# Will this change to a Trainium2 kernel pass its check?

The kernel runs 3 model parts in a row (bertl, olmo1, exaone) on the 8 cores of one Trainium2 chip. It is written with Tile and Bass and kept as a source tree under src/, which a build step joins into one file. The check builds it, runs it in the instruction-level simulator with the race detector on, and compares the outputs with a reference. The source before the change passes.

## The change

~~~diff
--- a/src/bertl/ffn.py
+++ b/src/bertl/ffn.py
@@ -1,26 +1,31 @@
 from src.bertl.config import A, B, CHUNKS
 from src.common.base import ACT, P
 from src.common.order import end
-def up(k, name):
+def up(k, name, chunk):
     nc, t, g = k.nc, k.t, A if name == "A" else B
     made, done = k.pe[0], k.ac[0]
     hid, n, blocks = t[f"b_hid{name}"], 8 * g.tok, g.width // P
-    tiles = [[(q * blocks + b, f"b_xg{chunk}", (b % 2) * P + q * g.tok) for b in range(2 * i, 2 * i + 2) for q in range(g.parts)] for i, chunk in enumerate(CHUNKS[name])]
-    order = [(j, x) for x in tiles[0] for j in range(4)] if len(tiles) > 1 else []
-    order += [(j, x) for j in range(4) for x in tiles[-1]]
-    left = [8] * 4
-    with k.section(f"b_up{name}") as ends:
-        for i, (j, (kt, xg, at)) in enumerate(order):
-            ins = nc.tensor.matmul(k.bank[j][:, 0:n], t["b_wup"][:, kt, j::4], t[xg][:, :, at : at + g.tok], start=left[j] == 8, stop=left[j] == 1)
-            left[j] -= 1
-            if name == "A" and not i:
-                k.pe[1].up(ins)
-            if not left[j]:
+    xg, last = t[f"b_xg{name}{chunk}"], chunk == len(CHUNKS[name]) - 1
+    tiles = [(q * blocks + 2 * chunk + b, b * P + q * g.tok) for b in range(2) for q in range(g.parts)]
+    def step(j, i):
+        kt, at = tiles[i]
+        return nc.tensor.matmul(k.bank[j][:, 0:n], t["b_wup"][:, kt, j::4], xg[:, :, at : at + g.tok], start=not chunk and not i, stop=last and i == len(tiles) - 1)
+    with k.section(f"b_up{name}{chunk}") as ends:
+        if last:
+            for j in range(4):
+                for i in range(len(tiles)):
+                    ins = step(j, i)
                 made.up(ins)
                 nc.scalar.wait_ge(made.sem, j + 1)
                 done.up(nc.scalar.activation(hid[:, j, :], k.bank[j][:, 0:n], ACT.Gelu_apprx_tanh, bias=t["b_bup"][:, j : j + 1], scale=1.0))
-        end(ends, made, *(t[f"b_xg{chunk}"] for chunk in CHUNKS[name]), t["b_wup"])
-        end(ends, done, hid, t["b_bup"], *k.bank[0:4])
+            end(ends, done, hid, t["b_bup"], *k.bank[0:4])
+        else:
+            made.up(step(0, 0))
+            for i, j in [(i, j) for i in range(len(tiles)) for j in range(4)][1:]:
+                ins = step(j, i)
+            made.up(ins)
+            end(ends, made, *k.bank[0:4])
+        end(ends, made, xg, t["b_wup"])
 def down(k, name):
     nc, t, g = k.nc, k.t, A if name == "A" else B
     made, by_ve, by_ac = k.pe[1], k.ve[0], k.ac[1]
--- a/src/bertl/out.py
+++ b/src/bertl/out.py
@@ -2,25 +2,28 @@
 from src.common import rows, vectors
 from src.common.order import end
 BANKS = {"A": (0, 1, 2, 7), "B": (6, 4, 5)}
-def project(k):
+def residual(k):
     nc, t, made = k.nc, k.t, k.pe[0]
-    with k.section("b_project") as ends:
+    with k.section("b_residual") as ends:
         for name, g in GROUPS:
             bank, own = k.bank[BANKS[name][0]], slice(0, 64) if name == "A" else slice(64, 96)
             for q in range(g.parts):
                 nc.tensor.matmul(bank[q * g.tok : (q + 1) * g.tok, 0 : g.width], t["ident"][own, own], t["b_xo"][own, q * g.width : (q + 1) * g.width], start=True, stop=False, skip_group_check=True)
-            vectors.add(k, bank, t[f"b_vec{name}"][:, VECTORS.index("b_o"), :], g.parts, g.width)
+            made.up(vectors.add(k, bank, t[f"b_vec{name}"][:, VECTORS.index("b_o"), :], g.parts, g.width))
+            end(ends, made, bank, t[f"b_vec{name}"], t[f"sel{g.parts}"])
+        end(ends, made, t["b_xo"], t["ident"])
+def project(k):
+    nc, t, made = k.nc, k.t, k.pe[0]
+    with k.section("b_project") as ends:
         for name, g in GROUPS:
             col = 0 if name == "A" else 64
             bank = k.bank[BANKS[name][0]]
             for r in range(8):
                 for q in range(g.parts):
                     ins = nc.tensor.matmul(bank[q * g.tok : (q + 1) * g.tok, 0 : g.width], t["b_got"][:, r, col : col + g.tok], t[f"b_wo{r // 2}"][:, r % 2, q * g.width : (q + 1) * g.width], start=False, stop=r == 7, skip_group_check=True)
-                if not r and name == "A":
-                    k.pe[1].up(ins)
             made.up(ins)
-            end(ends, made, bank, t[f"b_vec{name}"], t[f"sel{g.parts}"])
-        end(ends, made, t["b_got"], t["b_xo"], t["ident"], *(t[f"b_wo{i}"] for i in range(4)))
+            end(ends, made, bank)
+        end(ends, made, t["b_got"], *(t[f"b_wo{i}"] for i in range(4)))
 def spread(k, names):
     jobs = [(k.t[f"b_{v}{n}"], k.t[f"b_vec{n}"], k.t[f"b_vec{n}"][:, VECTORS.index(v), :], g.parts) for v in names for n, g in GROUPS]
     vectors.spread(k, "b_spread" + names[0], jobs, (4, 5))
--- a/src/olmo1/close.py
+++ b/src/olmo1/close.py
@@ -2,20 +2,20 @@
 from src.common.order import after, end
 def target(k, name, half):
     return k.t[f"o_allB{half}"][:, 0, :] if name == "B" else k.t["o_y1A"][:]
-def run(k, name, half):
+def run(k, name, halves):
     nc, t = k.nc, k.t
     pe, ve = k.pe[3], k.ve[3]
-    bank, src = k.bank[7 if name == "A" else 4], t[f"o_yg{half}"][:].rearrange("p r (b c) -> p r b c", c=32)
-    part = slice(64 * half, 64 * half + 64)
-    with k.section(f"o_close{name}{half}") as ends:
+    bank = k.bank[7 if name == "A" else 4]
+    src = [t[f"o_yg{h}"][:].rearrange("p r (b c) -> p r b c", c=32) for h in range(2)]
+    part = slice(64 * halves[0], 64 * halves[-1] + 64)
+    with k.section(f"o_close{name}{halves[0]}") as ends:
         for b in range(4):
             for r in range(8):
-                for q in range(2):
-                    to = bank[64 * half + q * 32 : 64 * half + q * 32 + 32, b * P : (b + 1) * P]
-                    ins = nc.tensor.matmul(to, src[:, r, 4 * q + b, :], t["ident"][:], start=r == 0, stop=r == 7)
+                for q in range(2 * halves[0], 2 * halves[-1] + 2):
+                    ins = nc.tensor.matmul(bank[q * 32 : q * 32 + 32, b * P : (b + 1) * P], src[q // 2][:, r, (4 * q + b) % 8, :], t["ident"][:], start=r == 0, stop=r == 7)
         pe.up(ins)
         after(nc.vector, pe)
-        ve.up(nc.vector.tensor_tensor(target(k, name, half)[part, :], bank[part, :], t[f"o_x1{name}"][part, :], ALU.add))
-        end(ends, pe, t[f"o_yg{half}"], t["ident"])
-        end(ends, ve, t[f"o_allB{half}" if name == "B" else "o_y1A"], bank, t[f"o_x1{name}"])
+        ve.up(nc.vector.tensor_tensor(target(k, name, halves[0])[part, :], bank[part, :], t[f"o_x1{name}"][part, :], ALU.add))
+        end(ends, pe, *(t[f"o_yg{h}"] for h in halves), t["ident"])
+        end(ends, ve, t[f"o_allB{halves[0]}" if name == "B" else "o_y1A"], bank, t[f"o_x1{name}"])
 
--- a/src/olmo1/ffn.py
+++ b/src/olmo1/ffn.py
@@ -10,15 +10,18 @@
         for i in range(8):
             ins = step(k, name, n, j, bank, chunk, i)
     return ins
+def gates_begin(k, name):
+    made = k.pe[1]
+    with k.section(f"o_gates{name}0") as ends:
+        made.up(step(k, name, "g", 0, k.bank[0], 0, 0))
+        for i, j in [(i, j) for i in range(8) for j in range(4)][1:]:
+            ins = step(k, name, "g", j, k.bank[j], 0, i)
+        made.up(ins)
+        end(ends, made, *(k.t[f"o_wg{i}"] for i in range(0, 8, 2)), k.t[f"o_hg{name}0"], *k.bank[0:4])
 def gates(k, name):
     nc, t = k.nc, k.t
     made, acted = k.pe[0], k.ac[0]
-    with k.section(f"o_gates{name}") as ends:
-        for i in range(8):
-            for j in range(4):
-                ins = step(k, name, "g", j, k.bank[j], 0, i)
-                if not i and not j:
-                    k.pe[1].up(ins)
+    with k.section(f"o_gates{name}1") as ends:
         for j in range(8):
             if j >= 4:
                 nc.tensor.wait_ge(acted.sem, j - 3)
--- a/src/olmo1/fold.py
+++ b/src/olmo1/fold.py
@@ -2,7 +2,7 @@
 from src.common.order import end
 def run(k, n):
     nc, t = k.nc, k.t
-    raw, col = t[f"o_raw{n}"], 256 * "qkv".index(n)
+    raw, out = t[f"o_raw{n}"], t[f"o_wf{n}"]
     half, whole = k.ac[2], k.ve[2]
     with k.section(f"o_fold{n}") as ends:
         for u in range(8):
@@ -11,6 +11,6 @@
                 nc.scalar.wait_ge(whole.sem, u - 3)
             half.up(nc.scalar.activation(tmp, raw[:, u, :], ACT.Copy, scale=t["cols"][:, u : u + 1]))
             nc.vector.wait_ge(half.sem, u + 1)
-            whole.up(nc.vector.scalar_tensor_tensor(t["o_wf"][:, u, col : col + 256], raw[:, 8 + u, :], t["cols"][:, 8 + u : 9 + u], tmp, ALU.mult, ALU.add))
-        end(ends, whole, raw, t["o_wf"], t["o_fold"], t["cols"])
+            whole.up(nc.vector.scalar_tensor_tensor(out[:, u, :], raw[:, 8 + u, :], t["cols"][:, 8 + u : 9 + u], tmp, ALU.mult, ALU.add))
+        end(ends, whole, raw, out, t["o_fold"], t["cols"])
 
--- a/src/olmo1/plan.py
+++ b/src/olmo1/plan.py
@@ -3,7 +3,7 @@
 def table():
     raw = (("q", 119, "b_up", "b_close"), ("k", 139, "b_up", "b_close"), ("v", 131, "b_close", "o_enter"))
     rows = [(f"o_raw{n}", at * KB, (P, 16, 256), BF, first, last) for n, at, first, last in raw]
-    rows += [("o_wf", 163 * KB, (P, 8, 768), BF, "b_out", "o_qkv"), ("o_fold", 127 * KB, (P, 4, 256), F32, "b_out", "o_enter")]
+    rows += [*((f"o_wf{n}", (163 + 4 * i) * KB, (P, 8, 256), BF, "b_out", "o_qkv") for i, n in enumerate("qkv")), ("o_fold", 127 * KB, (P, 4, 256), F32, "b_out", "o_enter")]
     rows += [(f"o_cs{i}", (179 + i) * KB, (P, 4, P), BF, "start", "b_flip") for i in range(2)]
     rows += [("vecs", 181 * KB, (48, P), BF, "start", "b_flip"), ("cols", 205 * KB + 512, (P, 48), F32, "b_flip", "end")]
     rows += [("o_cst", 193 * KB, (P, 2, 512), BF, "b_flip", "o_qkv")]
--- a/src/olmo1/qkv.py
+++ b/src/olmo1/qkv.py
@@ -7,7 +7,7 @@
     made, swapped, valued, _ = k.pe
     raw, out_v = k.ac[0], k.ac[1]
     first, turned = k.ve[0], k.ve[1]
-    wf, cst = t["o_wf"], t["o_cst"]
+    cst = t["o_cst"]
     rope = t["o_rope"]
     qbank, sbank, vbank = [k.bank[i] for i in (0, 1, 4, 5)], [k.bank[i] for i in (6, 7)], [k.bank[i] for i in (2, 3)]
     with k.section("o_qkv") as ends:
@@ -15,16 +15,15 @@
             return [(4 * q + 2 * chunk + b, b * 128 + q * 64) for b in range(2) for q in range(2)]
         def project(u, chunk):
             h, n = TURNED[u]
-            col = (0 if n == "q" else 256) + 128 * h
             for i, (kt, at) in enumerate(tiles(chunk)):
-                ins = nc.tensor.matmul(qbank[u][:], wf[:, kt, col : col + 128], t[f"o_ng{chunk}"][:, :, at : at + 64], start=not chunk and not i, stop=bool(chunk) and i == 3)
+                ins = nc.tensor.matmul(qbank[u][:], t[f"o_wf{n}"][:, kt, 128 * h : 128 * h + 128], t[f"o_ng{chunk}"][:, :, at : at + 64], start=not chunk and not i, stop=bool(chunk) and i == 3)
             return ins
         def values(i, chunk):
             for r in range(4):
                 part = slice(r % 2 * 64, r % 2 * 64 + 64)
                 for j, (kt, at) in enumerate(tiles(chunk)):
                     first = not chunk and not j and r < 2
-                    ins = nc.tensor.matmul(vbank[i][part, r // 2 * 256 : r // 2 * 256 + 256], t[f"o_ng{chunk}"][:, 4 * i + r, at : at + 64], wf[:, kt, 512:768], start=first, stop=bool(chunk) and j == 3, skip_group_check=True)
+                    ins = nc.tensor.matmul(vbank[i][part, r // 2 * 256 : r // 2 * 256 + 256], t[f"o_ng{chunk}"][:, 4 * i + r, at : at + 64], t["o_wfv"][:, kt, :], start=first, stop=bool(chunk) and j == 3, skip_group_check=True)
             return ins
         def swap(u):
             nc.tensor.wait_ge(raw.sem, u + 1)
@@ -67,7 +66,7 @@
             k.ve[2].up(second)
             nc.vector.wait_ge(k.ve[2].sem, u + 1)
             turned.up(nc.vector.tensor_tensor(t[f"o_{n}{h}"][:], rope[:, 2, :], rope[:, 3, :], ALU.add))
-        end(ends, swapped, t["o_ng0"], t["o_ng1"], wf, t["swap"])
+        end(ends, swapped, t["o_ng0"], t["o_ng1"], *(t[f"o_wf{n}"] for n in "qkv"), t["swap"])
         end(ends, raw, *qbank)
         end(ends, out_v, t["o_v"], *vbank)
         end(ends, turned, rope, cst, *sbank, *(t[f"o_{n}{h}"] for h, n in TURNED))
--- a/src/olmo1/tables.py
+++ b/src/olmo1/tables.py
@@ -5,7 +5,7 @@
     pe, ve = k.pe[0], k.ve[0]
     cst = t["o_cst"]
     with k.section("o_tables") as ends:
-        bank, other = k.bank[6][:].bitcast(BF), k.bank[7][:].bitcast(BF)
+        bank, other = k.bank[5][:].bitcast(BF), k.bank[7][:].bitcast(BF)
         for i in range(2):
             for b in range(4):
                 ins = nc.tensor.transpose(bank[:, (4 * i + b) * P : (4 * i + b + 1) * P], t[f"o_cs{i}"][:, b, :], t["ident"][:])
@@ -18,5 +18,5 @@
         nc.vector.wait_ge(pe.sem, 2)
         ve.up(nc.vector.tensor_copy(t["cols"][:], other[:, 0:48]))
         end(ends, pe, t["o_cs0"], t["o_cs1"], t["vecs"], t["ident"])
-        end(ends, ve, cst, t["cols"], k.bank[6], k.bank[7])
+        end(ends, ve, cst, t["cols"], k.bank[5], k.bank[7])
 
--- a/src/schedule.py
+++ b/src/schedule.py
@@ -30,11 +30,11 @@
     bridge(k, 7, 14)
     b_flip.run(k)
     b_attend.run(k)
-    o_tables.run(k)
-    bridge(k, 7, 10)
     with meeting(k, [t["b_got"]]) as m:
         scatter(m, 0, t["b_got"][:], t["b_mix"][:])
     b_out.spread(k, ("g_a", "b_a"))
+    b_out.residual(k)
+    bridge(k, 7, 8)
     b_out.project(k)
     with meeting(k, [t[f"b_xg{c}"] for c in ("A0", "A1", "B0")]) as m:
         for i, (n, g) in enumerate(GROUPS):
@@ -43,14 +43,16 @@
                 gather(m, 2 * i + j, t[f"b_xg{c}"][:], t[f"b_x1t{c}"][:])
             if n == "A":
                 b_out.spread(k, ("g_m", "b_m"))
-                bridge(k, 3, 14)
-                o_loads.projections(k, "qk", gate=(k.pe[1], 1))
+                o_tables.run(k)
+                bridge(k, 3, 10)
+                o_loads.projections(k, "qk", gate=(k.pe[0], 1))
                 o_loads.output(k, 0, 4)
-                b_ffn.up(k, "A")
+                b_ffn.up(k, n, 0)
+        b_ffn.up(k, "A", 1)
     with meeting(k, [t["b_ygA"], t["b_ygB"]]) as m:
         for i, n in enumerate("AB"):
             if i:
-                b_ffn.up(k, n)
+                b_ffn.up(k, n, 0)
             b_ffn.down(k, n)
             scatter(m, i, t[f"b_yg{n}"][:], t[f"b_yp{n}"][:])
             o_fold.run(k, "qk"[i])
@@ -61,9 +63,9 @@
         o_enter.run(k)
         for c in range(2):
             gather(m, c, t[f"o_ng{c}"][:], t[f"o_nt{c}"][:])
+    o_fold.run(k, "v")
     b_close.run(k, "B")
     o_enter.residual(k)
-    o_fold.run(k, "v")
     bridge(k, 7, 8)
 def olmo1(k):
     t = k.t
@@ -88,12 +90,13 @@
             for c in range(2):
                 gather(m, 2 * i + c, t[f"o_hg{n}{c}"][:], t[f"o_ht{n}{c}"][:])
             if n == "A":
+                o_loads.hidden(k, "g", (1, 3, 5, 7), gate=(k.pe[0], 1), piece=512)
                 e_keys.run(k)
-                o_loads.hidden(k, "g", (1, 3, 5, 7), gate=(k.pe[1], 1))
-                o_loads.hidden(k, "u", range(8))
+                o_loads.hidden(k, "u", range(8), gate=(k.pe[1], 1))
                 o_loads.down(k)
                 e_loads.queries(k)
-                o_ffn.gates(k, "A")
+                o_ffn.gates_begin(k, n)
+    o_ffn.gates(k, "A")
     o_ffn.ups(k, "A")
     for n, g in GROUPS:
         store_y0(k, g, 256 if n == "A" else 0, t[f"b_y0{n}"], y0[n])
@@ -123,29 +126,28 @@
 def group_b(k):
     t = k.t
     e_loads.small(k)
-    o_ffn.gate_up(k, "B", 0, 4)
-    o_close.run(k, "A", 0)
-    o_close.run(k, "A", 1)
+    o_ffn.gate_up(k, "B", 0, 3)
+    o_close.run(k, "A", (0, 1))
     with meeting(k, [t["e_xg"]], "e") as m:
         e_qkv.enter(k)
         gather(m, 0, t["e_xg"][:], t["e_xs"][:])
     e_loads.past(k, "v", gate=(k.pe[0], 1))
     e_loads.tiles(k, "e_wo", "exaone_w_o")
-    o_ffn.gate_up(k, "B", 4, 7)
+    o_ffn.gate_up(k, "B", 3, 6)
     e_qkv.run(k)
-    o_ffn.gate_up(k, "B", 7, 10)
+    o_ffn.gate_up(k, "B", 6, 10)
     e_attend.turn(k)
     e_attend.scores(k)
     e_loads.tiles(k, "e_wg", "exaone_w_gate")
     e_loads.up(k, 0, 3)
-    o_ffn.gate_up(k, "B", 10, 14)
+    o_ffn.gate_up(k, "B", 10, 13)
     e_attend.flip(k)
     e_attend.mix(k)
     e_loads.up(k, 3, 4)
     with meeting(k, [t["e_parts0"]], "e") as m:
         e_out.partial(k, "a", "e_wo", 2, "e_mT")
         gather(m, 0, t["e_parts0"][:], t["e_part"][:])
-    o_ffn.gate_up(k, "B", 14, 16)
+    o_ffn.gate_up(k, "B", 13, 16)
     with meeting(k, [t["o_allA"]], "first_A") as m:
         send_rows(k, m, 0)
     e_loads.tiles(k, "e_wd", "exaone_w_down", gate=(k.pe[3], 1))
@@ -164,7 +166,7 @@
         gather(m, 0, t["e_parts1"][:], t["e_part"][:])
     with meeting(k, [t["o_yg1"]]) as m:
         o_ffn.down(k, "B", 10, 14)
-        o_close.run(k, "B", 0)
+        o_close.run(k, "B", (0,))
         o_ffn.down(k, "B", 14, 16)
         scatter(m, 0, t["o_yg1"][:], t["o_yp1"][:])
     with meeting(k, [t["o_allB0"], t["o_allB1"]], "first_B") as m:
@@ -172,7 +174,7 @@
         store_rows(k, "B", (0, 1))
         e_out.total(k, "m", "e_parts1")
         e_out.add_norm(k, "m", 32)
-        o_close.run(k, "B", 1)
+        o_close.run(k, "B", (1,))
         send_rows(k, m, 1, 1)
     e_close.run(k)
     k.stores.put(k.outs[2][:, :], t["e_row"][:].rearrange("i h p c -> i (h p c)"))
~~~

## Review

The schedule is the place where the moved sections, bridges and gates meet. What order do the sections of src/schedule.py have before the change?

~~~text
$ cat -n src/schedule.py | sed -n '1,80p'
1	from src.bertl import attend as b_attend, close as b_close, ffn as b_ffn, flip as b_flip, loads as b_loads, out as b_out
2	from src.bertl import plan as b_plan
3	from src.bertl.config import CHUNKS, GROUPS
4	from src.common import consts
5	from src.common.base import BF
6	from src.common.exchange import gather, meeting, scatter
7	from src.common.first import Stores, to_first
8	from src.common.warm import bridge
9	from src.exaone import attend as e_attend, close as e_close, ffn as e_ffn, keys as e_keys, loads as e_loads, out as e_out
10	from src.exaone import plan as e_plan, qkv as e_qkv
11	from src.olmo1 import attend as o_attend, close as o_close, enter as o_enter, ffn as o_ffn, fold as o_fold, loads as o_loads, out as o_out
12	from src.olmo1 import plan as o_plan, qkv as o_qkv, tables as o_tables
13	LIFE = ["start", "b_flip", "b_qkv", "b_attend", "b_out", "b_up", "b_down", "b_close", "o_enter", "o_qkv", "o_attend", "o_out", "e_keys"]
14	LIFE += ["o_ffnA", "o_closeA", "e_qkv", "e_attend", "e_flip", "e_mix", "o_upB", "e_out", "e_norm", "e_ffn", "o_downB", "o_closeB", "e_close", "end"]
15	def place(k, arena):
16	    for table in (consts.table("start", "end"), b_plan.table(), o_plan.table(), e_plan.table()):
17	        arena.place(table, LIFE)
18	def run(k):
19	    k.stores = Stores(k)
20	    bertl(k)
21	    olmo1(k)
22	    group_b(k)
23	def bertl(k):
24	    t = k.t
25	    b_loads.first(k)
26	    consts.make(k.nc, t)
27	    b_loads.vectors(k)
28	    o_loads.first(k)
29	    b_loads.second(k, gate=(k.pe[2], 2))
30	    bridge(k, 7, 14)
31	    b_flip.run(k)
32	    b_attend.run(k)
33	    o_tables.run(k)
34	    bridge(k, 7, 10)
35	    with meeting(k, [t["b_got"]]) as m:
36	        scatter(m, 0, t["b_got"][:], t["b_mix"][:])
37	    b_out.spread(k, ("g_a", "b_a"))
38	    b_out.project(k)
39	    with meeting(k, [t[f"b_xg{c}"] for c in ("A0", "A1", "B0")]) as m:
40	        for i, (n, g) in enumerate(GROUPS):
41	            b_out.norm(k, n, g)
42	            for j, c in enumerate(CHUNKS[n]):
43	                gather(m, 2 * i + j, t[f"b_xg{c}"][:], t[f"b_x1t{c}"][:])
44	            if n == "A":
45	                b_out.spread(k, ("g_m", "b_m"))
46	                bridge(k, 3, 14)
47	                o_loads.projections(k, "qk", gate=(k.pe[1], 1))
48	                o_loads.output(k, 0, 4)
49	                b_ffn.up(k, "A")
50	    with meeting(k, [t["b_ygA"], t["b_ygB"]]) as m:
51	        for i, n in enumerate("AB"):
52	            if i:
53	                b_ffn.up(k, n)
54	            b_ffn.down(k, n)
55	            scatter(m, i, t[f"b_yg{n}"][:], t[f"b_yp{n}"][:])
56	            o_fold.run(k, "qk"[i])
57	    o_loads.projections(k, "v", gate=(k.pe[1], 1))
58	    o_loads.output(k, 4, 5)
59	    b_close.run(k, "A")
60	    with meeting(k, [t["o_ng0"], t["o_ng1"]]) as m:
61	        o_enter.run(k)
62	        for c in range(2):
63	            gather(m, c, t[f"o_ng{c}"][:], t[f"o_nt{c}"][:])
64	    b_close.run(k, "B")
65	    o_enter.residual(k)
66	    o_fold.run(k, "v")
67	    bridge(k, 7, 8)
68	def olmo1(k):
69	    t = k.t
70	    o_loads.gain(k)
71	    o_loads.output(k, 5, 16, gate=(k.pe[3], 1))
72	    o_loads.hidden(k, "g", (0, 2, 4, 6), piece=512)
73	    o_qkv.run(k)
74	    y0 = {n: k.nc.dram_tensor(f"y0{n}", [8, 128, g.width], BF) for n, g in GROUPS}
75	    with meeting(k, list(y0.values()), "first0") as m:
76	        for i, n in enumerate("AB"):
77	            to_first(k, m, i, y0[n][:, :, :], lambda r: [(y0[n][r, :, :], t[f"b_y0{n}"][:])])
78	    o_attend.run(k)
79	    with meeting(k, [t["o_got"]]) as m:
80	        scatter(m, 0, t["o_got"][:].rearrange("p r h c -> p r (h c)"), t["o_mix"][:].rearrange("p s h c -> p s (h c)"))
~~~

The lines show o_tables.run at line 33, before the b_got exchange; the change puts it inside the b_xg exchange, after b_out.norm for A. What is the remaining order, from line 80 on, with the bridges, gates and e_keys?

~~~text
$ cat -n src/schedule.py | sed -n '80,159p'
80	        scatter(m, 0, t["o_got"][:].rearrange("p r h c -> p r (h c)"), t["o_mix"][:].rearrange("p s h c -> p s (h c)"))
81	    o_out.spread(k)
82	    bridge(k, 7, 12)
83	    e_loads.past(k, "k", gate=(k.pe[1], 1))
84	    o_out.project(k)
85	    with meeting(k, [t[f"o_hg{n}{c}"] for n in "AB" for c in range(2)]) as m:
86	        for i, n in enumerate("AB"):
87	            o_out.norm(k, n)
88	            for c in range(2):
89	                gather(m, 2 * i + c, t[f"o_hg{n}{c}"][:], t[f"o_ht{n}{c}"][:])
90	            if n == "A":
91	                e_keys.run(k)
92	                o_loads.hidden(k, "g", (1, 3, 5, 7), gate=(k.pe[1], 1))
93	                o_loads.hidden(k, "u", range(8))
94	                o_loads.down(k)
95	                e_loads.queries(k)
96	                o_ffn.gates(k, "A")
97	    o_ffn.ups(k, "A")
98	    for n, g in GROUPS:
99	        store_y0(k, g, 256 if n == "A" else 0, t[f"b_y0{n}"], y0[n])
100	    with meeting(k, [t["o_yg0"], t["o_yg1"]]) as m:
101	        for c in range(2):
102	            o_ffn.down(k, "A", 8 * c, 8 * c + 8)
103	            scatter(m, c, t[f"o_yg{c}"][:], t[f"o_yp{c}"][:])
104	def store_y0(k, g, at, own, others):
105	    for q in range(g.parts):
106	        part, col = slice(q * g.tok, (q + 1) * g.tok), slice(q * g.width, (q + 1) * g.width)
107	        k.stores.put(k.outs[0][at : at + g.tok, col], own[part, :])
108	        rest = k.outs[0][at + g.tok : at + 8 * g.tok, col].rearrange("(r i) c -> r i c", i=g.tok)
109	        k.stores.put(rest, others[1:8, part, :])
110	def send_rows(k, m, i, half=None):
111	    name, part = ("o_allA", slice(0, 128)) if half is None else (f"o_allB{half}", slice(64 * half, 64 * half + 64))
112	    to, src = k.t[name], o_close.target(k, "A" if half is None else "B", half)
113	    to_first(k, m, i, to[:], lambda r: [(to[part, r, :], src[part, :])])
114	def store_rows(k, name, quarters):
115	    for q in quarters:
116	        part = slice(32 * q, 32 * q + 32)
117	        dst = k.outs[1][:, q * 512 : q * 512 + 512].rearrange("(r n i) c -> n i r c", n=2, i=32)["AB".index(name)]
118	        if name == "A":
119	            k.stores.put(dst[:, 0, :], k.t["o_y1A"][part, :])
120	            k.stores.put(dst[:, 1:8, :], k.t["o_allA"][part, 1:8, :])
121	        else:
122	            k.stores.put(dst, k.t[f"o_allB{q // 2}"][part, :, :])
123	def group_b(k):
124	    t = k.t
125	    e_loads.small(k)
126	    o_ffn.gate_up(k, "B", 0, 4)
127	    o_close.run(k, "A", 0)
128	    o_close.run(k, "A", 1)
129	    with meeting(k, [t["e_xg"]], "e") as m:
130	        e_qkv.enter(k)
131	        gather(m, 0, t["e_xg"][:], t["e_xs"][:])
132	    e_loads.past(k, "v", gate=(k.pe[0], 1))
133	    e_loads.tiles(k, "e_wo", "exaone_w_o")
134	    o_ffn.gate_up(k, "B", 4, 7)
135	    e_qkv.run(k)
136	    o_ffn.gate_up(k, "B", 7, 10)
137	    e_attend.turn(k)
138	    e_attend.scores(k)
139	    e_loads.tiles(k, "e_wg", "exaone_w_gate")
140	    e_loads.up(k, 0, 3)
141	    o_ffn.gate_up(k, "B", 10, 14)
142	    e_attend.flip(k)
143	    e_attend.mix(k)
144	    e_loads.up(k, 3, 4)
145	    with meeting(k, [t["e_parts0"]], "e") as m:
146	        e_out.partial(k, "a", "e_wo", 2, "e_mT")
147	        gather(m, 0, t["e_parts0"][:], t["e_part"][:])
148	    o_ffn.gate_up(k, "B", 14, 16)
149	    with meeting(k, [t["o_allA"]], "first_A") as m:
150	        send_rows(k, m, 0)
151	    e_loads.tiles(k, "e_wd", "exaone_w_down", gate=(k.pe[3], 1))
152	    store_rows(k, "A", range(4))
153	    with meeting(k, [t["o_yg0"]]) as m:
154	        o_ffn.down(k, "B", 0, 3)
155	        e_out.total(k, "a", "e_parts0")
156	        o_ffn.down(k, "B", 3, 5)
157	        e_out.add_norm(k, "a", 16)
158	        o_ffn.down(k, "B", 5, 8)
159	        scatter(m, 0, t["o_yg0"][:], t["o_yp0"][:])
~~~

Lines 18 to 80 of src/schedule.py place the sections but not the machinery. Which files and definitions exist in src/ for sections, semaphores, meetings, bridges, arena and loads?

~~~text
$ grep -rnE '^ *(def|class) .*(section|meeting|bridge|place|gate|end|after|up|projections|hidden|gather|scatter|Arena|Kernel|spread|add)\b' src
src/olmo1/ffn.py:46:def gate_up(k, name, lo, hi):
src/olmo1/loads.py:10:def projections(k, names, gate=None):
src/olmo1/loads.py:12:def output(k, lo, hi, gate=None):
src/olmo1/loads.py:15:def hidden(k, n, which, gate=None, piece=2048):
src/olmo1/loads.py:22:def down(k, gate=None):
src/olmo1/out.py:21:def spread(k):
src/bertl/ffn.py:4:def up(k, name):
src/bertl/loads.py:14:def second(k, gate):
src/bertl/out.py:24:def spread(k, names):
src/schedule.py:15:def place(k, arena):
src/common/warm.py:8:def bridge(k, bank, n):
src/common/arena.py:4:class Arena:
src/common/arena.py:10:    def place(self, table, life):
src/common/stream.py:6:    def feed(self, name, loads, queue=None, gate=None, piece=65536):
src/common/order.py:5:    def up(self, ins, by=1):
src/common/order.py:17:    def section(self, name):
src/common/order.py:28:def end(ends, count, *tensors, at=None):
src/common/order.py:30:def after(engine, count):
src/common/rows.py:5:class Group:
src/common/vectors.py:4:def add(k, bank, rows, parts, width):
src/common/vectors.py:6:def spread(k, name, jobs, banks):
src/common/exchange.py:4:def meeting(k, recvs, stream=None):
src/common/exchange.py:7:def scatter(cc, i, recv, send):
src/common/exchange.py:10:def gather(cc, i, recv, send):
src/common/exchange.py:13:def gather_dram(cc, i, recv, send):
src/common/softmax.py:46:    def spread(self, out, u, h):
src/exaone/loads.py:3:def past(k, n, gate=None):
src/exaone/loads.py:10:def tiles(k, name, src, gate=None):
src/exaone/loads.py:16:def up(k, lo, hi):
src/build.py:181:    def place(name):
~~~

The grep placed section, end and after in src/common/order.py, gates in src/common/stream.py. How does a section pass on its tensors and how are counters handled in order.py?

~~~text
$ cat -n src/common/order.py | sed -n '1,60p'
1	from contextlib import contextmanager
2	class Count:
3	    def __init__(self, tc, name):
4	        self.sem, self.n, self.past = tc.alloc_semaphore(name), 0, 0
5	    def up(self, ins, by=1):
6	        ins.then_inc(self.sem, by)
7	        self.n += by
8	        return self.n
9	class Kit:
10	    def __init__(self, tc, ins, outs):
11	        self.tc, self.nc, self.ins, self.outs = tc, tc.nc, ins, outs
12	        for name, n in (("pe", 4), ("ac", 4), ("ve", 5), ("po", 3)):
13	            setattr(self, name, [Count(tc, f"{name}{i}") for i in range(n)])
14	        self.counts = [*self.pe, *self.ac, *self.ve, *self.po]
15	        self.t = {}
16	    @contextmanager
17	    def section(self, name):
18	        for c in self.counts:
19	            c.past, c.n = c.past + c.n, 0
20	        ends, done = [], {}
21	        with self.tc.tile_critical(name=name, done=done):
22	            yield ends
23	            for c in self.counts:
24	                if c.n:
25	                    done[c.sem, c.n] = []
26	            for c, n, tensors in ends:
27	                done.setdefault((c.sem, n), []).extend(x[:] for x in tensors)
28	def end(ends, count, *tensors, at=None):
29	    ends.append((count, count.n if at is None else at, tensors))
30	def after(engine, count):
31	    engine.wait_ge(count.sem, count.n)
~~~

Each section resets the per-section counts in Kit.section (lines 18 to 27) and passes a done map of semaphore values and tensors to tile_critical; the gate is not shown there. How does src/common/stream.py turn a gate such as (k.pe[0], 1) into a wait?

~~~text
$ cat -n src/common/stream.py | sed -n '1,60p'
1	RING = 24
2	class Stream:
3	    def __init__(self, k):
4	        self.k, self.i = k, 0
5	        self.sems = [k.tc.alloc_semaphore(f"load{i}") for i in range(RING)]
6	    def feed(self, name, loads, queue=None, gate=None, piece=65536):
7	        nc = self.k.nc
8	        queue = queue or nc.sync
9	        for i in range(0, len(loads), RING):
10	            done = {}
11	            with self.k.tc.tile_critical(name=f"{name}{i}", done=done):
12	                if gate and not i:
13	                    queue.wait_ge(gate[0].sem, gate[0].past + gate[0].n + gate[1])
14	                for tensor, parts in loads[i : i + RING]:
15	                    sem = self.sems[self.i % RING]
16	                    self.i += 1
17	                    for dst, src in parts:
18	                        queue.dma_start(out=dst, in_=src, max_dma_last_dim=piece).then_inc(sem, 16)
19	                    done[sem, 16 * len(parts)] = [tensor[:]]
~~~

Line 13 of src/common/stream.py waits for past + n + gate, so a gate names the next increments issued after it. The change also edits the table of src/olmo1/plan.py. Which rows of the olmo1 table give offsets and lives for o_cs, vecs, o_wg, o_hg, o_yg and the raw weights?

~~~text
$ cat -n src/olmo1/plan.py | sed -n '1,50p'
1	from src.common.arena import KB
2	from src.common.base import BF, F32, P
3	def table():
4	    raw = (("q", 119, "b_up", "b_close"), ("k", 139, "b_up", "b_close"), ("v", 131, "b_close", "o_enter"))
5	    rows = [(f"o_raw{n}", at * KB, (P, 16, 256), BF, first, last) for n, at, first, last in raw]
6	    rows += [("o_wf", 163 * KB, (P, 8, 768), BF, "b_out", "o_qkv"), ("o_fold", 127 * KB, (P, 4, 256), F32, "b_out", "o_enter")]
7	    rows += [(f"o_cs{i}", (179 + i) * KB, (P, 4, P), BF, "start", "b_flip") for i in range(2)]
8	    rows += [("vecs", 181 * KB, (48, P), BF, "start", "b_flip"), ("cols", 205 * KB + 512, (P, 48), F32, "b_flip", "end")]
9	    rows += [("o_cst", 193 * KB, (P, 2, 512), BF, "b_flip", "o_qkv")]
10	    rows += [("o_n0", 96 * KB, (P, 512), BF, "b_close", "o_enter"), *((f"o_nt{i}", 97 * KB + 512 * i, (P, 256), BF, "b_close", "o_enter") for i in range(2))]
11	    rows += [(f"o_ng{i}", (175 + 4 * i) * KB, (P, 8, 256), BF, "o_enter", "o_qkv") for i in range(2)]
12	    rows += [("o_rope", 183 * KB, (P, 4, 512), BF, "o_qkv", "o_qkv")]
13	    rows += [(f"o_{n}{h}", (187 + 2 * h + i) * KB, (P, 512), BF, "o_qkv", "o_attend") for h in range(2) for i, n in enumerate("qk")]
14	    rows += [("o_v", 191 * KB, (P, 4, 256), BF, "o_qkv", "o_attend")]
15	    rows += [("o_p", 183 * KB, (P, 2, 2, 512), BF, "o_attend", "o_attend"), ("o_pT", 163 * KB, (P, 2, 2, 512), BF, "o_attend", "o_attend")]
16	    rows += [(f"o_r{h}", (195 + h) * KB, (P, 512), BF, "o_attend", "o_attend") for h in range(2)]
17	    rows += [("o_mix", 198 * KB, (P, 8, 2, 64), BF, "o_attend", "o_out"), ("o_got", 200 * KB, (P, 8, 2, 64), BF, "o_attend", "o_out")]
18	    rows += [("o_sm", 205 * KB + 704, (P, 2, 4), F32, "o_attend", "o_attend"), ("o_inv", 205 * KB + 736, (P, 4, 2), BF, "o_attend", "o_attend")]
19	    rows += [("o_st0", 205 * KB + 768, (P, 12), F32, "b_close", "o_enter")]
20	    rows += [(f"o_wo{i}", (99 + 4 * i) * KB, (P, 2048), BF, "b_up" if i < 4 else "b_close" if i < 5 else "o_qkv", "o_out") for i in range(16)]
21	    rows += [(f"o_wg{i}", (35 + 4 * i) * KB, (P, 2, 1024), BF, "o_qkv", "o_upB") for i in range(8)]
22	    rows += [(f"o_wu{i}", (67 + 4 * i) * KB, (P, 2, 1024), BF, "o_ffnA", "o_upB") for i in range(8)]
23	    rows += [(f"o_wd{j}", (99 + 4 * j) * KB, (P, 2048), BF, "o_ffnA", "o_downB") for j in range(8)]
24	    rows += [("o_gm", 175 * KB, (P, 512), BF, "o_attend", "o_out"), ("o_vec", 197 * KB, (4, 512), BF, "o_qkv", "o_out"), ("o_hid", 131 * KB, (P, 8, 256), BF, "o_ffnA", "o_downB")]
25	    rows += [("o_u", 195 * KB, (P, 512), F32, "o_out", "o_out")]
26	    rows += [("o_sgA", 163 * KB, (P, 8, 256), BF, "o_ffnA", "o_ffnA")]
27	    rows += [("o_sg", 163 * KB, (P, 2, 256), BF, "o_closeA", "o_upB")]
28	    for i, n in enumerate("AB"):
29	        rows += [
30	            (f"o_yd{n}", (202 + i) * KB, (P, 512), BF, "o_enter", "o_out"),
31	            (f"o_x1{n}", (167 + 2 * i) * KB, (P, 512), F32, "o_out", "o_close" + n),
32	            (f"o_h2{n}", (171 + i) * KB, (P, 512), BF, "o_out", "o_out"),
33	            *((f"o_ht{n}{c}", (173 + i) * KB + 512 * c, (P, 256), BF, "o_out", "o_ffnA") for c in range(2)),
34	            *((f"o_hg{n}{c}", (176 + 8 * i + 4 * c) * KB, (P, 8, 256), BF, "o_out", "o_ffnA" if n == "A" else "o_upB") for c in range(2)),
35	            (f"o_st{n}", 205 * KB + 832 + 64 * i, (P, 12), F32, "o_out", "o_out"),
36	        ]
37	    rows += [("o_y1A", 164 * KB, (P, 512), BF, "o_closeA", "end"), ("o_allA", 51 * KB, (P, 8, 512), BF, "e_out", "end")]
38	    for i in range(2):
39	        rows += [(f"o_allB{i}", (59 + 16 * i) * KB, (P, 8, 512), BF, "e_out", "end")]
40	        rows += [(f"o_yp{i}", (135 + 4 * i) * KB, (P, 8, 256), BF, "o_ffnA", "o_closeB"), (f"o_yg{i}", (143 + 4 * i) * KB, (P, 8, 256), BF, "o_ffnA", "o_closeB")]
41	    return rows
~~~

o_cs0, o_cs1 and vecs sit at 179 to 181.25 KB. Their lives stop at b_flip while the change reads them after b_got. Which rows of src/bertl/plan.py lie at 179 to 181.25 KB, at 163 to 175 KB and at 193 KB, with what lives?

~~~text
$ cat -n src/bertl/plan.py | sed -n '1,60p'
1	from src.bertl.config import GROUPS, SPREAD
2	from src.common.arena import KB
3	from src.common.base import BF, F32, P
4	def table():
5	    rows = [(f"b_x{i}", (99 + 2 * i) * KB, (P, 1024), BF, "start", "b_flip") for i in range(6)]
6	    rows += [(f"b_xt{b}", (111 + 6 * b) * KB, (P, 8, 384), BF, "b_flip", "b_attend") for b in range(2)]
7	    rows += [(f"b_w{n}", (123 + 2 * i) * KB, (P, 8, P), BF, "start", "b_attend") for i, n in enumerate("qkv")]
8	    for b in range(2):
9	        rows += [(f"b_{n}t{b}", 129 * KB + 768 * (2 * i + b), (P, 384), BF, "b_qkv", "b_attend") for i, n in enumerate("qk")]
10	        rows += [(f"b_v{b}", 132 * KB + 768 * b, (P, 3, P), BF, "b_qkv", "b_attend")]
11	        rows += [(f"b_r{b}", 145 * KB + 512 + 768 * b, (P, 384), BF, "b_attend", "b_attend")]
12	        rows += [(f"b_pT{b}", 136 * KB + 512 + 4608 * b, (P, 2, 3, 384), BF, "b_attend", "b_attend")]
13	    rows += [("b_p", 133 * KB + 512, (P, 2, 2, 384), BF, "b_attend", "b_attend"), ("b_sm", 192 * KB + 512, (P, 2, 4), F32, "b_attend", "b_attend"), ("b_inv", 192 * KB + 544, (P, 6, 2), BF, "b_attend", "b_attend")]
14	    rows += [(f"b_wo{i}", (147 + 4 * i) * KB, (P, 2, 1024), BF, "start", "b_out") for i in range(4)]
15	    for i, n in enumerate(SPREAD):
16	        rows += [(f"b_{n}A", (183 + i) * KB, (P, 512), BF, "b_attend", "b_close"), (f"b_{n}B", 187 * KB + 512 * i, (P, 256), BF, "b_attend", "b_close")]
17	    rows += [("b_vecA", 3 * KB, (2, 6, 512), BF, "start", "b_close"), ("b_vecB", 9 * KB, (4, 6, 256), BF, "start", "b_close")]
18	    rows += [("b_xo", 189 * KB, (96, 1024), BF, "start", "b_out")]
19	    rows += [(f"b_b{n}", 192 * KB + 32 * i, (P, 4 if n == "up" else 1), F32, "start", "b_down") for i, n in enumerate(("q", "k", "up"))]
20	    rows += [("b_bv", 192 * KB + 256, (P, P), BF, "start", "b_attend")]
21	    rows += [("b_mix", 199 * KB + 512, (P, 8, 96), BF, "b_attend", "b_out"), ("b_got", 201 * KB, (P, 8, 96), BF, "b_attend", "b_out")]
22	    rows += [("b_wup", 35 * KB, (P, 8, 512), BF, "start", "b_down"), ("b_wdn", 43 * KB, (P, 4, 1024), BF, "start", "b_down")]
23	    for n, g in GROUPS:
24	        a = n == "A"
25	        size = g.width * 2
26	        rows += [
27	            (f"b_z{n}", (195 if a else 197) * KB, (P, g.width), F32, "b_out", "b_close"),
28	            (f"b_hid{n}", (63 if a else 67) * KB, (P, 4, 8 * g.tok), BF, "b_up", "b_down"),
29	            (f"b_x1{n}", 93 * KB + (0 if a else 1024), (P, g.width), BF, "b_out", "b_close"),
30	            (f"b_st{n}", 98 * KB + (0 if a else 64), (P, 12), F32, "b_out", "b_close"),
31	            (f"b_y0{n}", 204 * KB + (0 if a else 1024), (P, g.width), BF, "b_close", "o_out"),
32	        ]
33	    for i, n in enumerate(("A0", "A1", "B0")):
34	        rows += [(f"b_x1t{n}", 94 * KB + 512 * (i + 1), (P, 256), BF, "b_out", "b_up"), (f"b_xg{n}", (51 + 4 * i) * KB, (P, 8, 256), BF, "b_out", "b_down")]
35	    for i, (n, g) in enumerate(GROUPS):
36	        rows += [(f"b_yp{n}", (69 + 8 * i) * KB, (P, 8, 8 * g.tok), BF, "b_down", "b_close")]
37	        rows += [(f"b_yg{n}", (81 + 8 * i) * KB, (P, 8, 8 * g.tok), BF, "b_down", "b_close")]
38	    return rows
~~~

No row of b_plan lies on 163 to 183 KB, so o_cs stays unshared until o_ng1. Which banks and counts does the norm for B in src/olmo1/out.py use while o_gatesA0 leaves banks 0 to 3 open?

~~~text
$ cat -n src/olmo1/out.py | sed -n '1,60p'
1	from src.common import rows, vectors
2	from src.common.order import after, end
3	from src.olmo1.config import EPS, G
4	BANKS = {"A": (0, 1, 2, 5), "B": (6, 4, 7, 5)}
5	def project(k):
6	    nc, t, made = k.nc, k.t, k.pe[0]
7	    with k.section("o_project") as ends:
8	        for name in "AB":
9	            nc.tensor.matmul(k.bank[BANKS[name][0]][:], t["ident"][:], t[f"o_yd{name}"][:], start=True, stop=False, skip_group_check=True)
10	        for name, col in (("A", 0), ("B", 32)):
11	            bank = k.bank[BANKS[name][0]]
12	            for i in range(16):
13	                h, r = divmod(i, 8)
14	                for q in range(4):
15	                    ins = nc.tensor.matmul(bank[q * 32 : q * 32 + 32, :], t["o_got"][:, r, h, col : col + 32], t[f"o_wo{2 * r + h}"][:, q * 512 : q * 512 + 512], start=False, stop=i == 15, skip_group_check=True)
16	                if not i and name == "A":
17	                    k.pe[1].up(ins)
18	            made.up(ins)
19	            end(ends, made, bank, t[f"o_yd{name}"])
20	        end(ends, made, t["o_got"], t["ident"], *(t[f"o_wo{i}"] for i in range(16)))
21	def spread(k):
22	    vectors.spread(k, "o_spread", [(k.t["o_gm"], k.t["o_vec"], k.t["o_vec"][:], G.parts)], (7,))
23	def norm(k, name):
24	    nc, t = k.nc, k.t
25	    ve, pe, kept = k.ve[3], k.pe[3], k.ac[3]
26	    bank, sbank, *flips = (k.bank[i] for i in BANKS[name])
27	    x1, h2, tmp = (t[f"o_{n}{name}"] for n in ("x1", "h2", "st"))
28	    with k.section(f"o_norm{name}") as ends:
29	        mean, rstd = rows.stats(k, bank[:], G, tmp[:], sbank, EPS)
30	        rows.apply(k, h2[:], bank[:], mean, rstd, t["o_gm"][:], None, t["o_u"][:])
31	        after(nc.scalar, ve)
32	        kept.up(nc.scalar.copy(x1[:], bank[:]))
33	        rows.flip(k, [t[f"o_ht{name}0"], t[f"o_ht{name}1"]], h2[:], flips, 512)
34	        end(ends, ve, t[f"o_ht{name}0"], at=ve.n - 1)
35	        end(ends, ve, h2, tmp, t[f"o_ht{name}1"], sbank, *flips, t["o_u"], t["o_gm"], t["eps6"])
36	        end(ends, kept, x1, bank)
37	        end(ends, pe, t["ident"], t["mean4"])
38	        end(ends, k.po[2], t["half"])
~~~

o_out norm B uses banks 6, 4, 7, 5, so the four open banks stay untouched there. Which banks and waits does src/exaone/keys.py use, and does its first pe[0] increment depend on the odd o_wg tiles?

~~~text
$ cat -n src/exaone/keys.py | sed -n '1,40p'
1	from src.common.base import BF, P
2	from src.common.order import end
3	def run(k):
4	    nc, t = k.nc, k.t
5	    flipped, by_ve, by_ac = k.pe[0], k.ve[0], k.ac[0]
6	    banks = [k.bank[i] for i in (7, 3, 4, 5)]
7	    with k.section("e_keys") as ends:
8	        for u in range(8):
9	            bank = banks[u % 4][:].bitcast(BF)
10	            if u >= 4:
11	                nc.tensor.wait_ge((by_ac if u % 2 else by_ve).sem, u // 2 - 1)
12	            for i in range(8):
13	                src = t[f"e_kp{u // 2}"][:, 2 * (u % 2) + i // 4, 2 * (i % 4) : 2 * (i % 4) + 2, :].rearrange("p c e -> p (c e)")
14	                ins = nc.tensor.transpose(bank[:, i * P : (i + 1) * P], src, t["ident"][:])
15	            flipped.up(ins)
16	            out = t[f"e_kT{u // 2}"][:, 2 * (u % 2) : 2 * (u % 2) + 2, :].rearrange("p b s -> p (b s)")
17	            if u % 2:
18	                nc.scalar.wait_ge(flipped.sem, u + 1)
19	                by_ac.up(nc.scalar.copy(out, bank))
20	            else:
21	                nc.vector.wait_ge(flipped.sem, u + 1)
22	                by_ve.up(nc.vector.tensor_copy(out, bank))
23	        end(ends, flipped, *(t[f"e_kp{i}"] for i in range(4)), t["ident"])
24	        end(ends, by_ve, *(t[f"e_kT{i}"] for i in range(4)), *banks)
25	        end(ends, by_ac, *(t[f"e_kT{i}"] for i in range(4)), *banks)
~~~

e_keys raises pe[0] from e_kp and ident, so it can open the odd o_wg gate. Who reads cols, vecs, o_cst, o_cs or o_wf over the whole of src/, and does any reader precede the moved o_tables?

~~~text
$ grep -rnE '"cols"|"vecs"|"o_cst"|o_cs|o_wf|o_fold|sel[24]' src
src/olmo1/tables.py:6:    cst = t["o_cst"]
src/olmo1/tables.py:11:                ins = nc.tensor.transpose(bank[:, (4 * i + b) * P : (4 * i + b + 1) * P], t[f"o_cs{i}"][:, b, :], t["ident"][:])
src/olmo1/tables.py:13:        pe.up(nc.tensor.transpose(other[:, 0:48], t["vecs"][:], t["ident"][0:48, 0:48]))
src/olmo1/tables.py:19:        ve.up(nc.vector.tensor_copy(t["cols"][:], other[:, 0:48]))
src/olmo1/tables.py:20:        end(ends, pe, t["o_cs0"], t["o_cs1"], t["vecs"], t["ident"])
src/olmo1/tables.py:21:        end(ends, ve, cst, t["cols"], k.bank[6], k.bank[7])
src/olmo1/plan.py:6:    rows += [("o_wf", 163 * KB, (P, 8, 768), BF, "b_out", "o_qkv"), ("o_fold", 127 * KB, (P, 4, 256), F32, "b_out", "o_enter")]
src/olmo1/plan.py:7:    rows += [(f"o_cs{i}", (179 + i) * KB, (P, 4, P), BF, "start", "b_flip") for i in range(2)]
src/olmo1/plan.py:8:    rows += [("vecs", 181 * KB, (48, P), BF, "start", "b_flip"), ("cols", 205 * KB + 512, (P, 48), F32, "b_flip", "end")]
src/olmo1/plan.py:9:    rows += [("o_cst", 193 * KB, (P, 2, 512), BF, "b_flip", "o_qkv")]
src/olmo1/fold.py:7:    with k.section(f"o_fold{n}") as ends:
src/olmo1/fold.py:9:            tmp = t["o_fold"][:, u % 4, :]
src/olmo1/fold.py:12:            half.up(nc.scalar.activation(tmp, raw[:, u, :], ACT.Copy, scale=t["cols"][:, u : u + 1]))
src/olmo1/fold.py:14:            whole.up(nc.vector.scalar_tensor_tensor(t["o_wf"][:, u, col : col + 256], raw[:, 8 + u, :], t["cols"][:, 8 + u : 9 + u], tmp, ALU.mult, ALU.add))
src/olmo1/fold.py:15:        end(ends, whole, raw, t["o_wf"], t["o_fold"], t["cols"])
src/olmo1/loads.py:7:            load(out=t[f"o_cs{i}"][:, :, h * 64 : h * 64 + 64], in_=I[f"olmo1_{n}"][:, :].rearrange("(t p) e -> p t e", p=P))
src/olmo1/loads.py:9:        load(out=t["vecs"][16 * i : 16 * i + 16, :], in_=I[n][:].rearrange("(k p) -> k p", p=P))
src/olmo1/qkv.py:10:    wf, cst = t["o_wf"], t["o_cst"]
src/schedule.py:11:from src.olmo1 import attend as o_attend, close as o_close, enter as o_enter, ffn as o_ffn, fold as o_fold, loads as o_loads, out as o_out
src/schedule.py:56:            o_fold.run(k, "qk"[i])
src/schedule.py:66:    o_fold.run(k, "v")
src/common/consts.py:16:    ("sel2", 206 * 1024, (2, P), BF),
src/common/consts.py:17:    ("sel4", 206 * 1024 + 256, (4, P), BF),
src/common/vectors.py:3:SEL = {2: "sel2", 4: "sel4"}
src/exaone/out.py:47:        ve.up(nc.vector.tensor_tensor(tmp3, tmp3, t["cols"][:, gain : gain + 16].unsqueeze(2).to_broadcast([P, 16, B]), ALU.mult))
src/exaone/out.py:53:        end(ends, ve, bank, small, ss, tmp, x1, t["e_x1h"], t["cols"])
~~~

The readers of cols and o_wf also depend on gates, and the v projection load waits for pe[1]. Which increment in src/bertl/close.py opens that gate, for A or B?

~~~text
$ cat -n src/bertl/close.py | sed -n '1,45p'
1	from src.bertl.config import A, B, EPS, VECTORS
2	from src.common import rows, vectors
3	from src.common.base import P
4	from src.common.order import after, end
5	def run(k, name):
6	    nc, t, g = k.nc, k.t, A if name == "A" else B
7	    ve, pe = k.ve[3], k.pe[3]
8	    bank, sbank = (k.bank[i] for i in ((0, 1) if name == "A" else (3, 4)))
9	    z, y0, tmp = (t[f"b_{n}{name}"] for n in ("z", "y0", "st"))
10	    src = t[f"b_yg{name}"][:].rearrange("p r (b c) -> p r b c", c=g.tok)
11	    with k.section(f"b_close{name}") as ends:
12	        nc.tensor.matmul(bank[:, 0 : g.width], t["ident"][:], t[f"b_x1{name}"][:], start=True, stop=False, skip_group_check=True)
13	        vectors.add(k, bank, t[f"b_vec{name}"][:, VECTORS.index("b_down"), :], g.parts, g.width)
14	        blocks = g.width // P
15	        for b in range(blocks):
16	            for r in range(8):
17	                for q in range(g.parts):
18	                    c = q * blocks + b
19	                    ins = nc.tensor.matmul(bank[q * g.tok : (q + 1) * g.tok, b * P : (b + 1) * P], src[:, r, c, :], t["ident"][:], start=False, stop=r == 7, skip_group_check=True)
20	                if not r and not b:
21	                    k.pe[1].up(ins)
22	        pe.up(ins)
23	        after(nc.vector, pe)
24	        rowz = bank[:, 0 : g.width]
25	        mean, rstd = rows.stats(k, rowz, g, tmp[:], sbank, EPS)
26	        rows.apply(k, y0[:], rowz, mean, rstd, t[f"b_g_m{name}"][:], t[f"b_b_m{name}"][:], z[:])
27	        end(ends, ve, z, y0, tmp, bank, sbank, t[f"b_g_m{name}"], t[f"b_b_m{name}"], t["eps5"])
28	        end(ends, pe, t[f"b_yg{name}"], t["ident"], t[g.mean], t[f"b_x1{name}"], t[f"b_vec{name}"], t[f"sel{g.parts}"])
29	        end(ends, k.po[2], t["half"])
~~~

b_close line 21 raises pe[1] for A, ahead of o_fold v. Does b_out.norm for B touch banks 0 to 3, which b_upA0 leaves open?

~~~text
$ cat -n src/bertl/out.py | sed -n '1,60p'
1	from src.bertl.config import CHUNKS, EPS, GROUPS, VECTORS
2	from src.common import rows, vectors
3	from src.common.order import end
4	BANKS = {"A": (0, 1, 2, 7), "B": (6, 4, 5)}
5	def project(k):
6	    nc, t, made = k.nc, k.t, k.pe[0]
7	    with k.section("b_project") as ends:
8	        for name, g in GROUPS:
9	            bank, own = k.bank[BANKS[name][0]], slice(0, 64) if name == "A" else slice(64, 96)
10	            for q in range(g.parts):
11	                nc.tensor.matmul(bank[q * g.tok : (q + 1) * g.tok, 0 : g.width], t["ident"][own, own], t["b_xo"][own, q * g.width : (q + 1) * g.width], start=True, stop=False, skip_group_check=True)
12	            vectors.add(k, bank, t[f"b_vec{name}"][:, VECTORS.index("b_o"), :], g.parts, g.width)
13	        for name, g in GROUPS:
14	            col = 0 if name == "A" else 64
15	            bank = k.bank[BANKS[name][0]]
16	            for r in range(8):
17	                for q in range(g.parts):
18	                    ins = nc.tensor.matmul(bank[q * g.tok : (q + 1) * g.tok, 0 : g.width], t["b_got"][:, r, col : col + g.tok], t[f"b_wo{r // 2}"][:, r % 2, q * g.width : (q + 1) * g.width], start=False, stop=r == 7, skip_group_check=True)
19	                if not r and name == "A":
20	                    k.pe[1].up(ins)
21	            made.up(ins)
22	            end(ends, made, bank, t[f"b_vec{name}"], t[f"sel{g.parts}"])
23	        end(ends, made, t["b_got"], t["b_xo"], t["ident"], *(t[f"b_wo{i}"] for i in range(4)))
24	def spread(k, names):
25	    jobs = [(k.t[f"b_{v}{n}"], k.t[f"b_vec{n}"], k.t[f"b_vec{n}"][:, VECTORS.index(v), :], g.parts) for v in names for n, g in GROUPS]
26	    vectors.spread(k, "b_spread" + names[0], jobs, (4, 5))
27	def norm(k, name, g):
28	    nc, t = k.nc, k.t
29	    ve, pe = k.ve[3], k.pe[3]
30	    bank, sbank, *flips = (k.bank[i] for i in BANKS[name])
31	    z, x1, tmp = (t[f"b_{n}{name}"] for n in ("z", "x1", "st"))
32	    with k.section(f"b_norm{name}") as ends:
33	        rowz = bank[:, 0 : g.width]
34	        mean, rstd = rows.stats(k, rowz, g, tmp[:], sbank, EPS)
35	        rows.apply(k, x1[:], rowz, mean, rstd, t[f"b_g_a{name}"][:], t[f"b_b_a{name}"][:], z[:])
36	        outs = [t[f"b_x1t{n}"] for n in CHUNKS[name]]
37	        rows.flip(k, outs, x1[:], flips, g.width)
38	        for i, out in enumerate(reversed(outs)):
39	            end(ends, ve, out, at=ve.n - i)
40	        end(ends, ve, z, x1, tmp, bank, sbank, *flips, t[f"b_g_a{name}"], t[f"b_b_a{name}"], t["eps5"])
41	        end(ends, pe, t["ident"], t[g.mean])
42	        end(ends, k.po[2], t["half"])
~~~

b_norm for B takes banks 6, 4 and 5, so banks 0 to 3 stay with b_upA0. Open sums now span sections, and o_close interleaves four 32-row groups in bank 7 without skip_group_check. The group check of the library and src/exaone/plan.py were not opened.

## Verdict

1. The change moves o_tables and o_fold v, splits b_project, b_up A and o_gates, regates loads, splits o_wf and shifts cuts. Each section passes its semaphore values and listed tensors to tile_critical.
2. Bytes: the three o_wf tiles fill the old 163 to 175 KB. No row printed from the bertl plan covers o_cs or vecs at 179 to 181.25 KB; o_ng1 follows at o_enter. cols is read first by o_fold q, after the moved o_tables.
3. Banks: the residual holds 0 and 6; the bridge right after it uses 7. b_upA0 holds 0 to 3 while b_norm B uses 6, 4, 5. o_gatesA0 holds 0 to 3 while o_norm B uses 6, 4, 7, 5. o_tables avoids 6 by taking 5.
4. Gates: stream.py line 13 counts past + n. The qk load opens at b_upA0; the odd o_wg load at keys.py line 15, which reads e_kp and ident; the u load at o_gatesA0, which reads even o_wg; the v load at close.py line 21 for A, before o_fold v. No cycle appears.
5. Open, likely harmless: the group check for four quadrants in o_close and for sums across sections; two were interleaved before. The gates weigh most; they come out closed.

Forecast: passes.

## The check

~~~text
tile_stack_bertl_olmo1_exaone.py: 41 modules, 1648 lines
Relative error of output 0 in the simulator: 3.507e-03
Relative error of output 1 in the simulator: 6.203e-03
Relative error of output 2 in the simulator: 9.223e-03
1 passed
~~~

## What the pass rests on

The check passed, with relative errors of 3.507e-03, 6.203e-03 and 9.223e-03 on outputs 0, 1 and 2, so it confirms the forecast without saying why. The move of o_tables from bank 6 to bank 5 is a candidate: bank 6 holds the B sum until b_norm B. How do stats and apply in src/common/rows.py read that bank?

~~~text
$ cat -n src/common/rows.py | sed -n '1,60p'
1	from dataclasses import dataclass
2	from src.common.base import ALU
3	from src.common.order import after
4	@dataclass(frozen=True)
5	class Group:
6	    tok: int
7	    parts: int
8	    width: int
9	    @property
10	    def mean(self):
11	        return f"mean{self.parts}"
12	def stats(k, z, g, tmp, bank, eps):
13	    nc, t, ve, pe, po = k.nc, k.t, k.ve[3], k.pe[3], k.po[2]
14	    st, mv, m, r = tmp[:, 0:6], tmp[:, 6:8], tmp[:, 8:10], tmp[:, 10:11]
15	    ve.up(nc.vector.bn_stats(st, z))
16	    after(nc.vector, ve)
17	    ve.up(nc.vector.bn_aggr(mv, st))
18	    after(nc.vector, ve)
19	    ve.up(nc.vector.scalar_tensor_tensor(mv[:, 1:2], mv[:, 0:1], mv[:, 0:1], mv[:, 1:2], ALU.mult, ALU.add))
20	    after(nc.tensor, ve)
21	    pe.up(nc.tensor.matmul(bank[:, 0:2], t[g.mean][:], mv, start=True, stop=True))
22	    after(nc.vector, pe)
23	    ve.up(nc.vector.tensor_tensor(m, bank[:, 0:2], t[eps][:], ALU.add))
24	    after(nc.vector, ve)
25	    ve.up(nc.vector.scalar_tensor_tensor(r, m[:, 0:1], m[:, 0:1], m[:, 1:2], ALU.mult, ALU.subtract, reverse1=True))
26	    after(nc.gpsimd, ve)
27	    po.up(nc.gpsimd.tensor_tensor(r, r, t["half"][:], ALU.pow))
28	    return m[:, 0:1], r
29	def apply(k, out, z, mean, rstd, gain, bias, scratch):
30	    nc, ve = k.nc, k.ve[3]
31	    ve.up(nc.vector.scalar_tensor_tensor(scratch, z, mean, gain, ALU.subtract, ALU.mult))
32	    after(nc.vector, ve)
33	    after(nc.vector, k.po[2])
34	    if bias is None:
35	        ve.up(nc.vector.tensor_scalar(out, scratch, rstd, None, ALU.mult))
36	    else:
37	        ve.up(nc.vector.scalar_tensor_tensor(out, scratch, rstd, bias, ALU.mult, ALU.add))
38	def flip(k, outs, src, banks, width):
39	    nc, t, ve, pe = k.nc, k.t, k.ve[3], k.pe[3]
40	    n = width // len(outs)
41	    after(nc.tensor, ve)
42	    for i, (out, bank) in enumerate(zip(outs, banks)):
43	        to = bank[:].bitcast(src.dtype)
44	        for at in range(0, n, 128):
45	            ins = nc.tensor.transpose(to[:, at : at + 128], src[:, i * n + at : i * n + at + 128], t["ident"][:])
46	        pe.up(ins)
47	    for i, (out, bank) in enumerate(zip(outs, banks)):
48	        nc.vector.wait_ge(pe.sem, pe.n - len(outs) + 1 + i)
49	        ve.up(nc.vector.tensor_copy(out[:], bank[:].bitcast(src.dtype)[:, 0:n]))
~~~

In src/common/rows.py stats takes bn_stats of the passed bank slice at line 15, and apply reads it again at line 31, with no copy of the sum kept elsewhere. With o_tables put back on bank 6, do the tables replace the finished B sum ahead of b_norm B, and how does the check report that?

The change moves o_tables behind b_project and b_norm A, ahead of b_norm B. From b_residual until b_norm B, bank 6 holds the B sum, so o_tables takes bank 5. Back on bank 6, four of its eight transposes write cosines over that finished sum. No race and no cycle is expected, and the tensor stays bank6. bn_stats and apply for B then normalise table bits read as F32, and the B rows of output 0 should be wrong.

~~~diff
--- a/src/olmo1/tables.py
+++ b/src/olmo1/tables.py
@@ -5,7 +5,7 @@
     pe, ve = k.pe[0], k.ve[0]
     cst = t["o_cst"]
     with k.section("o_tables") as ends:
-        bank, other = k.bank[5][:].bitcast(BF), k.bank[7][:].bitcast(BF)
+        bank, other = k.bank[6][:].bitcast(BF), k.bank[7][:].bitcast(BF)
         for i in range(2):
             for b in range(4):
                 ins = nc.tensor.transpose(bank[:, (4 * i + b) * P : (4 * i + b + 1) * P], t[f"o_cs{i}"][:, b, :], t["ident"][:])
@@ -18,5 +18,5 @@
         nc.vector.wait_ge(pe.sem, 2)
         ve.up(nc.vector.tensor_copy(t["cols"][:], other[:, 0:48]))
         end(ends, pe, t["o_cs0"], t["o_cs1"], t["vecs"], t["ident"])
-        end(ends, ve, cst, t["cols"], k.bank[5], k.bank[7])
+        end(ends, ve, cst, t["cols"], k.bank[6], k.bank[7])
 
~~~

Wrong values are likely: the build and the run should finish without a race or a deadlock, and the comparison should fail at output 0 with a relative error far above 3.507e-03, because b_norm B reads tables from bank 6.

~~~text
tile_stack_bertl_olmo1_exaone.py: 41 modules, 1648 lines
Relative error of output 0 in the simulator: 7.799e-01
Relative error of output 1 in the simulator: 6.203e-03
Relative error of output 2 in the simulator: 9.223e-03
E   AssertionError: relative error 7.799377e-01 > 2e-2 in output 0
E   assert 0.7799377227815002 < 0.02
1 failed
~~~

## Why

The change moves o_tables in src/schedule.py behind b_project and b_norm A but ahead of b_norm B. BANKS in src/bertl/out.py gives group B's sum bank 6, and b_norm B reads it there through stats and apply of src/common/rows.py. The changed src/olmo1/tables.py transposes o_cs0 and o_cs1 into bank 5, and that kernel passed. With bank 6 put back, the transposes overwrote the sum: the run finished, but output 0 had a relative error of 7.799e-01 against 3.507e-03; outputs 1 and 2 kept their errors. The runs do not isolate the moved load gates, the sums left open across sections, the split o_wf or the new gate_up cuts. In these runs o_tables held on banks with no sum still to be read, and failed on one with such a sum.

Read before the verdict: src/schedule.py:1-80, src/schedule.py:80-159, src/common/order.py:1-60, src/common/stream.py:1-60, src/olmo1/plan.py:1-50, src/bertl/plan.py:1-60, src/olmo1/out.py:1-60, src/exaone/keys.py:1-40, src/bertl/close.py:1-45, src/bertl/out.py:1-60.
